# Will this change to a Trainium2 kernel pass its check?

The kernel runs 3 model parts in a row (qwen306, citri, f5) on the 8 cores of one Trainium2 chip. It is written with Tile and Bass and kept as a source tree under src/, which a build step joins into one file. The check builds it, runs it in the instruction-level simulator with the race detector on, and compares the outputs with a reference. The source before the change passes.

## The change

~~~diff
--- a/src/citri/gate.py
+++ b/src/citri/gate.py
@@ -1,5 +1,5 @@
 from concourse import mybir
-from src.common.exchange import all_gather
+from src.common.exchange import to_zero
 from src.common.order import Section
 from src.citri.config import COLS, CT, POSITIONS
 from src.citri.halo import blank_outside
@@ -53,7 +53,11 @@
         s.act.need(s.pe(m))
         m = s.act(nc.scalar.copy(t["y1n"][0:88, :], ar.bank16(0)[0:88, 0:768]))
         s.ends_at(m, t["y1n"], t["y1T"], c.ident, ar.psum[0])
-    all_gather(k, t["y1all"][0:88], t["y1n"][0:88, :], "R p f -> S p R f")
-    nc.sync.dma_start(out=out[0:512, :].rearrange("(r t) d -> t r d", t=64), in_=t["y1all"][0:64])
-    nc.sync.dma_start(out=out[512:640, :].rearrange("(r t) d -> t r d", t=16), in_=t["y1all"][72:88])
+    to_zero(k, t["y1all"][0:88], t["y1n"][0:88, :])
+    with k.tc.If(nc.sync.partition_id() == 0):
+        for r0, all8 in ((0, t["y1n"][:].unsqueeze(1)), (1, t["y1all"][:, 1:8])):
+            r1 = r0 + all8.shape[1]
+            for first, n, slot in ((0, 64, 0), (512, 16, 72)):
+                rows = out[first + n * r0 : first + n * r1, :]
+                nc.sync.dma_start(out=rows.rearrange("(r t) d -> t r d", t=n), in_=all8[slot : slot + n])
 
--- a/src/f5/mlp.py
+++ b/src/f5/mlp.py
@@ -1,5 +1,5 @@
 from concourse import mybir
-from src.common.exchange import all_gather
+from src.common.exchange import to_zero
 from src.common.order import Section
 from src.f5.config import GATE_A, GATE_M, HT, KT, SHIFT_M
 from src.f5.norm import modulated
@@ -65,7 +65,9 @@
         s.ends_at(last, f["hid"])
         s.ends_at(out, f["y2n"], f["y2T"], ar.psum[3], ar.psum[2], ar.psum[0], c.ident)
 def send_out(k):
-    f, out = k.f, k.outs[2]
-    all_gather(k, f["y2all"][:], f["y2n"][:], "R p f -> S p R f")
-    k.nc.sync.dma_start(out=out[:, :].rearrange("(r t) d -> t r d", t=64), in_=f["y2all"][:])
+    nc, f, out = k.nc, k.f, k.outs[2]
+    to_zero(k, f["y2all"][:], f["y2n"][:])
+    with k.tc.If(nc.sync.partition_id() == 0):
+        nc.sync.dma_start(out=out[0:64, :], in_=f["y2n"][:])
+        nc.sync.dma_start(out=out[64:512, :].rearrange("(r t) d -> t r d", t=64), in_=f["y2all"][:, 1:8])
 
~~~

## Review

The diff swaps all_gather for to_zero in src/citri/gate.py and src/f5/mlp.py and puts the output DMAs under a core-0 condition. Where are to_zero, all_gather and the tiles y1all, y1n, y2all and y2n defined and used in src/?

~~~text
$ grep -rnE 'to_zero|all_gather|y1all|y1n|y2all|y2n' src
src/citri/mix.py:2:from src.common.exchange import all_gather
src/citri/mix.py:104:    all_gather(k, t["parts"][:], t["part"][:], "R p f -> S p R f")
src/citri/gate.py:2:from src.common.exchange import all_gather
src/citri/gate.py:54:        m = s.act(nc.scalar.copy(t["y1n"][0:88, :], ar.bank16(0)[0:88, 0:768]))
src/citri/gate.py:55:        s.ends_at(m, t["y1n"], t["y1T"], c.ident, ar.psum[0])
src/citri/gate.py:56:    all_gather(k, t["y1all"][0:88], t["y1n"][0:88, :], "R p f -> S p R f")
src/citri/gate.py:57:    nc.sync.dma_start(out=out[0:512, :].rearrange("(r t) d -> t r d", t=64), in_=t["y1all"][0:64])
src/citri/gate.py:58:    nc.sync.dma_start(out=out[512:640, :].rearrange("(r t) d -> t r d", t=16), in_=t["y1all"][72:88])
src/citri/plan.py:30:    "y1n": (22880, [P, 768], BF16),
src/citri/plan.py:31:    "y1all": (24416, [P, 8, 768], BF16),
src/citri/halo.py:2:from src.common.exchange import all_gather
src/citri/halo.py:15:    all_gather(k, t["eA"][:, 1:17, :].rearrange("p (a r) x -> p a r x", a=2), t["eS"][:], "R p a x -> S p a R x")
src/qwen306/mlp.py:3:from src.common.exchange import to_zero
src/qwen306/mlp.py:62:    to_zero(k, q["y0all"][:], q["y0n"][:])
src/common/exchange.py:8:def all_gather(k, out, src, pattern):
src/common/exchange.py:12:def to_zero(k, out, src):
src/f5/mlp.py:2:from src.common.exchange import all_gather
src/f5/mlp.py:59:        out = s.act(nc.scalar.copy(f["y2n"][:], ar.bank16(7)[0:64, :]))
src/f5/mlp.py:66:        s.ends_at(out, f["y2n"], f["y2T"], ar.psum[3], ar.psum[2], ar.psum[0], c.ident)
src/f5/mlp.py:69:    all_gather(k, f["y2all"][:], f["y2n"][:], "R p f -> S p R f")
src/f5/mlp.py:70:    k.nc.sync.dma_start(out=out[:, :].rearrange("(r t) d -> t r d", t=64), in_=f["y2all"][:])
src/f5/setup.py:2:from src.common.exchange import all_gather
src/f5/setup.py:56:    all_gather(k, f["mod"][:].rearrange("p (r f) -> p r f", r=8), f["modS"][:], "R p f -> S p R f")
src/f5/plan.py:38:    "y2n": (19456, [64, 1024], BF16),
src/f5/plan.py:39:    "y2all": (24416, [64, 8, 1024], BF16),
src/f5/attention.py:2:from src.common.exchange import all_gather, all_to_all
src/f5/attention.py:19:    all_gather(k, f["hA"][:].rearrange("p r k t -> p r (k t)"), f["hS"][:].rearrange("p k t -> p (k t)"), "R p f -> S p R f")
~~~

The grep places both helpers at lines 8 and 12 of src/common/exchange.py, and shows to_zero already in use at line 62 of src/qwen306/mlp.py. What do to_zero and all_gather send, which cores receive, and which semaphores and queues do they use?

~~~text
$ cat -n src/common/exchange.py | sed -n '1,60p'
1	from concourse import mybir
2	from concourse.replica_groups import CoreAddress, get_dma_mask_from_physical, logical_to_physical_core_id
3	ALL = [list(range(8))]
4	def all_to_all(k, pairs, pattern):
5	    with k.tc.collective(replica_groups=ALL, shared_outs=[out for out, _ in pairs], sems=1) as cc:
6	        inc = sum(cc.remote_dma_broadcast_einops(out, src, remote_sem=cc.sems[0], rearrange=pattern) for out, src in pairs)
7	        cc.wait_inc(cc.sems[0], inc, acquire=[out for out, _ in pairs])
8	def all_gather(k, out, src, pattern):
9	    with k.tc.collective(replica_groups=ALL, shared_outs=[out], sems=1) as cc:
10	        inc = cc.remote_dma_broadcast_einops(out, src, remote_sem=cc.sems[0], repeat=pattern)
11	        cc.wait_inc(cc.sems[0], inc, acquire=[out])
12	def to_zero(k, out, src):
13	    with k.tc.collective(replica_groups=ALL, shared_outs=[out], sems=1, stream="out") as cc:
14	        for arm in k.tc.SwitchCoreId([mybir.EngineType.Pool]):
15	            rank = arm.logical % 8
16	            me, zero = arm.pa.phys, logical_to_physical_core_id(arm.logical - rank, arm.node_id_4)
17	            if rank:
18	                mask = get_dma_mask_from_physical(me, zero)
19	                to = CoreAddress.from_physical(zero)
20	                cc.remote_dma(out[:, rank], src, remote_sem=cc.sems[0], pid=to.pnc, routing_id=to.rid, dma_engine_mask=mask)
21	            else:
22	                got = sum(get_dma_mask_from_physical(logical_to_physical_core_id(arm.logical + r, arm.node_id_4), zero).bit_count() for r in range(1, 8))
23	                cc.wait_entry_barrier(synchronizes=[out])
24	                cc.wait_inc(cc.sems[0], got, acquire=[out])
~~~

In lines 12 to 24 ranks 1 to 7 send into slot rank of rank 0 from Pool, rank 0 calls wait_entry_barrier and wait_inc, and slot 0 stays unwritten; the stream is named "out". In what order does src/main.py run turn_out, the two send_out functions and the other phases?

~~~text
$ cat -n src/main.py | sed -n '1,80p'
1	from contextlib import ExitStack
2	from src.common.exchange import all_to_all
3	from src.common.kit import Kit
4	from src.citri import plan as cplan
5	from src.citri.gate import gate, turn_out
6	from src.citri.halo import edges
7	from src.citri.mix import mix
8	from src.f5 import plan as fplan
9	from src.f5.attention import attention as f5_attention, enter as f5_enter
10	from src.f5.mlp import mlp as f5_mlp, send_out as f5_send_out
11	from src.f5.setup import modulation
12	from src.qwen306 import plan as qplan
13	from src.qwen306.attention import attention
14	from src.qwen306.mlp import mlp, send_out
15	from src.qwen306.oproj import oproj, own_x
16	from src.qwen306.qkv import qkv
17	from src.qwen306.start import start, vectors
18	EIGHT = ("core_a", "core_b", "hbm")
19	def input_shard_spec():
20	    spec = {f"qwen306_w_{n}": (None, EIGHT) for n in "qkv"}
21	    spec |= {f"f5_w_{n}": (None, EIGHT) for n in ("q", "k", "v", "mod")}
22	    return spec | {f"f5_b_{n}": (EIGHT,) for n in ("q", "k", "v", "mod")}
23	def tile_stack_qwen306_citri_f5_kernel(tc, ins, outs):
24	    with ExitStack() as stack:
25	        k = Kit(tc, ins, outs, stack)
26	        k.q = k.arena.plan(qplan.TABLE, "q")
27	        k.t = k.arena.plan(cplan.TABLE, "c")
28	        k.stream.plan(qplan.loads(ins))
29	        k.stream.plan(cplan.loads(ins))
30	        k.f = k.arena.plan(fplan.TABLE, "f")
31	        k.stream.plan(fplan.loads(ins))
32	        start(k)
33	        qkv(k)
34	        own_x(k)
35	        k.stream.fill("up5")
36	        vectors(k)
37	        attention(k)
38	        all_to_all(k, [(k.q["mixA"][:, h].rearrange("p r h t -> p r (h t)"), k.q["mixS"][:, h].rearrange("p s h t -> p s (h t)")) for h in range(2)], "R p S f -> S p R f")
39	        oproj(k)
40	        k.stream.fill("down3")
41	        mlp(k)
42	        k.stream.fill("fwo0")
43	        edges(k)
44	        send_out(k)
45	        mix(k, 0)
46	        gate(k, 0)
47	        mix(k, 1)
48	        modulation(k)
49	        gate(k, 1)
50	        f5_enter(k)
51	        turn_out(k)
52	        f5_attention(k)
53	        f5_mlp(k)
54	        f5_send_out(k)
~~~

src/main.py runs turn_out at line 51, before f5_attention, f5_mlp and f5_send_out. The first grep showed users of the exchange helpers but not the remaining collectives. Which lines of src/ open a collective, a stream or an If, and which call the functions turn_out and send_out?

~~~text
$ grep -rnE 'collective|stream=|tc\.If|turn_out|send_out|SwitchCoreId|partition_id|all_to_all|gpsimd' src
src/citri/mix.py:12:            m = s.pool(k.nc.gpsimd.tensor_scalar(out=k.t[f"dg{b}"][:, i, :], in0=k.consts.ident[:], scalar1=k.consts.col(f"taps{b}", i), scalar2=None, op0=ALU.mult))
src/citri/gate.py:48:def turn_out(k):
src/citri/halo.py:6:    k.pid = nc.vector.partition_id()
src/main.py:2:from src.common.exchange import all_to_all
src/main.py:5:from src.citri.gate import gate, turn_out
src/main.py:10:from src.f5.mlp import mlp as f5_mlp, send_out as f5_send_out
src/main.py:14:from src.qwen306.mlp import mlp, send_out
src/main.py:38:        all_to_all(k, [(k.q["mixA"][:, h].rearrange("p r h t -> p r (h t)"), k.q["mixS"][:, h].rearrange("p s h t -> p s (h t)")) for h in range(2)], "R p S f -> S p R f")
src/main.py:44:        send_out(k)
src/main.py:51:        turn_out(k)
src/main.py:54:        f5_send_out(k)
src/qwen306/mlp.py:60:def send_out(k):
src/qwen306/mlp.py:63:    with k.tc.If(nc.sync.partition_id() == 0):
src/qwen306/qkv.py:47:                rstd[i] = s.pool(nc.gpsimd.tensor_tensor(out=rx[:, i : i + 1], in0=ex[:, i : i + 1], in1=c.minus_half[:], op=ALU.pow))
src/qwen306/qkv.py:67:                m = s.pool(nc.gpsimd.tensor_tensor(out=ssh[:, i, :], in0=ssh[:, i, :], in1=c.minus_half[:].to_broadcast([128, 3]), op=ALU.pow))
src/qwen306/oproj.py:8:    pid = nc.sync.partition_id()
src/common/norm.py:17:    m = s.pool(nc.gpsimd.tensor_tensor(out=rs[0:n, :], in0=rs[0:n, :], in1=c.minus_half[0:n, :], op=ALU.pow))
src/common/order.py:23:        self.pool = Lane(nc.gpsimd, kit.sems["pool"])
src/common/consts.py:29:        ident = s.pool(nc.gpsimd.affine_select(out=self.ident[:], in_=self.ident[:], pattern=[[-1, P]], compare_op=ALU.not_equal, fill=1.0, base=0, channel_multiplier=1))
src/common/consts.py:31:        mask = s.pool(nc.gpsimd.affine_select(out=self.mask[:], in_=self.mask[:], pattern=[[-1, P]], compare_op=ALU.is_ge, fill=FAR, base=0, channel_multiplier=1))
src/common/exchange.py:4:def all_to_all(k, pairs, pattern):
src/common/exchange.py:5:    with k.tc.collective(replica_groups=ALL, shared_outs=[out for out, _ in pairs], sems=1) as cc:
src/common/exchange.py:9:    with k.tc.collective(replica_groups=ALL, shared_outs=[out], sems=1) as cc:
src/common/exchange.py:13:    with k.tc.collective(replica_groups=ALL, shared_outs=[out], sems=1, stream="out") as cc:
src/common/exchange.py:14:        for arm in k.tc.SwitchCoreId([mybir.EngineType.Pool]):
src/f5/mlp.py:67:def send_out(k):
src/f5/setup.py:8:    a = s.pool(nc.gpsimd.memset(f["turn"][:], 0.0))
src/f5/setup.py:9:    b = s.pool(nc.gpsimd.memset(f["spread"][:], 0.0))
src/f5/setup.py:13:        turn = s.pool(nc.gpsimd.affine_select(out=half, in_=half, pattern=[[-2, 64]], compare_op=ALU.not_equal, fill=fill, base=odd - 1, channel_multiplier=1))
src/f5/setup.py:15:    spread = s.pool(nc.gpsimd.affine_select(out=wide, in_=wide, pattern=[[0, 2], [-1, 32], [0, 2]], compare_op=ALU.not_equal, fill=1.0, base=0, channel_multiplier=1))
src/f5/attention.py:2:from src.common.exchange import all_gather, all_to_all
src/f5/attention.py:93:    all_to_all(k, [(f["mA"][:], f["mS"][:])], "R p S t -> S p R t")
~~~

The citri and f5 plans start y1all and y2all at the same 24416; the first to_zero fills y0all from y0n in a third plan. At which offsets does the qwen306 plan place its tiles, y0n and y0all among them?

~~~text
$ grep -rnE '^    "|TABLE' src/qwen306/plan.py
3:TABLE = {
5:    "xT": (16384, [P, 2, 8, 128], BF16),
6:    "ropeA": (20480, [P, 8, 2, 128], BF16),
7:    "ropeB": (24576, [P, 8, 2, 128], BF16),
8:    "cos": (32768, [P, 8, 64], BF16),
9:    "sin": (33792, [P, 8, 64], BF16),
10:    "gain": (35840, [P, 256], BF16),
11:    "qk": (36864, [P, 2, 384], BF16),
12:    "t1": (38400, [P, 2, 384], BF16),
13:    "t2": (39936, [P, 2, 384], BF16),
14:    "rop": (41472, [P, 2, 384], BF16),
15:    "junkx": (43008, [P, 1024], BF16),
16:    "junk": (28672, [P, 2, 384], BF16),
17:    "stat": (45056, [P, 128], F32),
18:    "qkT": (45568, [P, 3, 1024], BF16),
19:    "V": (51712, [P, 8, 128], BF16),
20:    "prob": (0, [P, 2, 2, 1024], BF16),
21:    "probT": (8192, [P, 2, 2048], BF16),
22:    "mixS": (53760, [P, 2, 8, 2, 64], BF16),
23:    "mixA": (57856, [P, 2, 8, 2, 64], BF16),
24:    "xo": (61952, [P, 1024], BF16),
25:    "xoT": (64000, [P, 8, 128], BF16),
26:    "x2T": (0, [P, 8, 128], F32),
27:    "sqT": (16384, [P, 8, 128], BF16),
28:    "h2T": (18432, [P, 8, 128], BF16),
29:    "hidT": (20480, [P, 24, 128], BF16),
30:    "sil": (26624, [P, 2, 512], F32),
31:    "rb": (30720, [P, 128], F32),
32:    "y0T": (31232, [P, 8, 128], BF16),
33:    "y0n": (33280, [P, 1024], BF16),
34:    "y0all": (36864, [P, 8, 1024], BF16),
~~~

y1all 24416 to 36704 (8*768*2) covers y0n 33280 to 35328, so the order of the collectives matters. The stream named "out" in line 13 of src/common/exchange.py needs its definition. Which lines of lib/concourse/tile.py give a stream or the entry barrier of tc.collective its rules?

~~~text
$ grep -rnE 'def (collective|wait_entry_barrier|remote_dma|wait_inc|_entry_barrier[a-z_]*|SwitchCoreId)\b|[Ss]treams? (of|is|shares|orders)|same stream|`stream`' lib/concourse/tile.py
(library or docs, not printed)
~~~

The grep pointed to lib/concourse/tile.py lines 2266 to 2365 for the collective, line 1200 for the barrier and line 1987 for a test on the stream. What rules do lines 2300 to 2379 set for the stream, the entry barrier and the semaphores of two collectives on one stream?

~~~text
$ cat -n lib/concourse/tile.py | sed -n '2300,2379p'
(library or docs, not printed)
~~~

How do lines 606 to 685 of lib/concourse/tile.py describe the shared token and semaphores of a stream?

~~~text
$ cat -n lib/concourse/tile.py | sed -n '606,685p'
(library or docs, not printed)
~~~

By tile.py lines 618 to 620, collectives alike in replica groups, stream and alternate_barrier_sems use the same barrier semaphores (with the flag, two sets in turn; those kept by an entry aside); lines 2363 to 2367 want the flag where a body's transfers leave some cores of a group untied to others. to_zero does not pass it. Hazards: early barrier-semaphore counts on stream "out"; y1all over y0n; y2all over y1all and y0all; slot reuse. Which lines of lib/concourse/tile.py deal with alternate_barrier_sems and the allocation?

~~~text
$ grep -rnE 'alternate_barrier_sems|tie every|ties every|_opened_by_token|collective_sems_ring|num_collective|collective_ring' lib/concourse/tile.py
(library or docs, not printed)
~~~

The last grep pointed to lib/concourse/tile.py lines 2398 and 2417 for the allocation. How do lines 2394 to 2473 choose ring slots, and what does the ready signal of a second collective on stream "out" wait for?

~~~text
$ cat -n lib/concourse/tile.py | sed -n '2394,2473p'
(library or docs, not printed)
~~~

By tile.py lines 2422 to 2425 a ready signal is held until announced arrivals have come in, both for its own ring slots and for those of its key's last collective, save any which that one settled. Lines 2394 to 2473 stop before the signal itself. How do lines 2474 to 2553 issue the ready signal and build the wait that counts it, and with which priority and dependencies?

~~~text
$ cat -n lib/concourse/tile.py | sed -n '2474,2553p'
(library or docs, not printed)
~~~

tile.py lines 2481 to 2492 issue the first ready signal at high priority, with the shared buffers as its release (outside HBM pairs), the issue-order token and the slots to wait for, those of the key's previous collective among them. Which lines of lib/concourse/tile.py state how many slots the ring has?

~~~text
$ grep -rnE 'num_coll|n_coll|collective_sem_count|collective_slots|(ring|slots).*(default|four|two|eight|[0-9]+ (slots|semaphores))|_collective_slot_ids|coll.*: int = [0-9]' lib/concourse/tile.py
(library or docs, not printed)
~~~

tile.py line 1478 sets a default of 8 slots. Counting the helpers' uses in src/main.py order gives ten collectives, so with that default turn_out takes slot 8 and f5_send_out slot 2.

## Verdict

1. The change puts turn_out and f5_send_out on to_zero, so stream "out" carries three collectives instead of one.
2. Before, both were all_gather on the default stream: each core received from each peer before its next ready signal on that stream.
3. In to_zero (exchange.py 12-24) ranks 1-7 receive no data. By tile.py 618-620 the three, alike in replica groups, stream and alternate_barrier_sems and without an entry, use one set of barrier semaphores, and 2363-2367 asks for alternate_barrier_sems when a body's transfers leave some cores of a group untied to others. Line 13 does not pass it.
4. The ready signal is high priority (2481-2492) and waits for shared_outs, its slots and those of its key's previous collective. Eight ring slots by default (1478): turn_out, eighth, and f5_send_out, tenth, take slots 8 and 2, the latter last used by edges, before the first to_zero. Neither slot ties the cores after the preceding to_zero.
5. One rank can likely signal the next barrier while another still waits for the last; an early signal may stand in for a missing one. The schedule was not seen: order on Pool behind a default-stream wait could close this, so it is weighed as open and likely to fire.
6. Bytes: y1all (24416 to 36704) covers y0n (33280 to 35328). shared_outs goes into the signal's release (2429-2492), which likely covers local reads.
7. Slot 0 is unwritten; the new DMAs take rank 0 from y1n and y2n.
8. Semaphore race weighs most.

Forecast: semaphore race.

## The check

~~~text
tile_stack_qwen306_citri_f5.py: 27 modules, 1302 lines
E   concourse.bass_interp.WorkerRaceCondition: Worker process crashed during simulation: 1 (exit code 1), 2 (exit code 1), 4 (exit code 1), 5 (exit code 1), 6 (exit code 1), 7 (exit code 1)
E   Worker 1 raised bass_rust.SemaphoreRace: core 1 (I-5087) increments semaphore 254:monotonic_254 from 32 to 34 and is ordered neither after Pool (I-3854)'s wait for it >= 32 nor after core 0 (I-3847) (incremented it to 18), core 6 (I-3847) (incremented it to 20), core 1 (I-3847) (incremented it to 22), core 5 (I-3847) (incremented it to 24), core 3 (I-3847) (incremented it to 26), core 4 (I-3847) (incremented it to 28), core 2 (I-3847) (incremented it to 30), core 7 (I-3847) (incremented it to 32), which that wait counted: on hardware it may land first and be what that wait saw instead.
E   (The other workers' errors are in this exception's `raised`, and on stderr.)
1 failed
~~~

## Finding the cause

The detector reported a semaphore race: I-5087 increments semaphore 254 from 32 to 34, unordered with the Pool wait I-3854 for 32. Which lines of the failed check's output name the instructions I-5087, I-3854 and I-3847 or their source lines?

~~~text
$ grep -rnE 'I-5087|I-3854|I-3847' check.log
31:bass_rust.SemaphoreRace: core 1 (I-5087) increments semaphore 254:monotonic_254 from 34 to 36 and is ordered neither after Pool (I-3852)'s wait for it >= 32 nor after core 4 (I-3847) (incremented it to 18), core 6 (I-3847) (incremented it to 20), core 1 (I-3847) (incremented it to 22), core 5 (I-3847) (incremented i
47:bass_rust.SemaphoreRace: core 1 (I-5087) increments semaphore 254:monotonic_254 from 34 to 36 and is ordered neither after Pool (I-3858)'s wait for it >= 32 nor after core 3 (I-3847) (incremented it to 18), core 6 (I-3847) (incremented it to 20), core 1 (I-3847) (incremented it to 22), core 5 (I-3847) (incremented i
63:bass_rust.SemaphoreRace: core 1 (I-5087) increments semaphore 254:monotonic_254 from 32 to 34 and is ordered neither after Pool (I-3854)'s wait for it >= 32 nor after core 0 (I-3847) (incremented it to 18), core 6 (I-3847) (incremented it to 20), core 1 (I-3847) (incremented it to 22), core 5 (I-3847) (incremented i
79:bass_rust.SemaphoreRace: core 1 (I-5087) increments semaphore 254:monotonic_254 from 34 to 36 and is ordered neither after Pool (I-3853)'s wait for it >= 32 nor after core 5 (I-3847) (incremented it to 18), core 6 (I-3847) (incremented it to 20), core 1 (I-3847) (incremented it to 22), core 3 (I-3847) (incremented i
93:bass_rust.SemaphoreRace: Pool (I-3850) waits for semaphore $254 monotonic_254 >= 32, which can be met by core 6 (I-3847) (incremented it to 18), core 1 (I-3847) (incremented it to 20), core 5 (I-3847) (incremented it to 22), core 3 (I-3847) (incremented it to 24), core 4 (I-3847) (incremented it to 26), core 2 (I-38
109:bass_rust.SemaphoreRace: core 4 (I-5087) increments semaphore 254:monotonic_254 from 34 to 36 and is ordered neither after Pool (I-3856)'s wait for it >= 32 nor after core 1 (I-3847) (incremented it to 18), core 6 (I-3847) (incremented it to 20), core 5 (I-3847) (incremented it to 22), core 3 (I-3847) (incremented 
124:E   Worker 1 raised bass_rust.SemaphoreRace: core 1 (I-5087) increments semaphore 254:monotonic_254 from 32 to 34 and is ordered neither after Pool (I-3854)'s wait for it >= 32 nor after core 0 (I-3847) (incremented it to 18), core 6 (I-3847) (incremented it to 20), core 1 (I-3847) (incremented it to 22), core 5 (I
~~~

Besides the log's instruction names, the remedy of two semaphore sets needs its rules. What do lines 1853 to 1930 of lib/concourse/tile.py, to which an earlier grep pointed, do with alternate_barrier_sems on a named stream?

~~~text
$ cat -n lib/concourse/tile.py | sed -n '1853,1930p'
(library or docs, not printed)
~~~

Line 1998 of the same file was a hit of the earlier grep. Which limits or refusals do lines 1975 to 2010 carry?

~~~text
$ cat -n lib/concourse/tile.py | sed -n '1975,2010p'
(library or docs, not printed)
~~~

The printed messages show several cores raising the race on I-5087 against the counts up to 32 but no source lines. tile.py line 1892 gives two sets to a collective with the flag and no entry, and lines 2413 to 2421 one token for both. Where does lib/concourse allocate barrier semaphores?

~~~text
$ grep -rnE '_get_or_alloc_barrier_monotonic_sems|SETS_IN_TURN|reserve_barrier|barrier_monotonic' lib/concourse
(library or docs, not printed)
~~~

The failing core's report may hold more detail. What do lines 85 to 126 of check.log say on the wait that increments of I-5087 can meet?

~~~text
$ cat -n check.log | sed -n '85,126p'
93	bass_rust.SemaphoreRace: Pool (I-3850) waits for semaphore $254 monotonic_254 >= 32, which can be met by core 6 (I-3847) (incremented it to 18), core 1 (I-3847) (incremented it to 20), core 5 (I-3847) (incremented it to 22), core 3 (I-3847) (incremented it to 24), core 4 (I-3847) (incremented it to 26), core 2 (I-3847) (incremented it to 28), core 0 (I-3847) (incremented it to 30), core 7 (I-3847) (incremented it to 32) and also by core 4 (I-3847) (incremented it to 26), core 2 (I-3847) (incremented it to 28), core 0 (I-3847) (incremented it to 30), core 7 (I-3847) (incremented it to 32), core 1 (I-5087) (incremented it to 34), core 4 (I-5087) (incremented it to 36), core 5 (I-5087) (incremented it to 38), core 3 (I-5087) (incremented it to 40): on hardware the wait may pass after either.
94	Worker 2 failed:
109	bass_rust.SemaphoreRace: core 4 (I-5087) increments semaphore 254:monotonic_254 from 34 to 36 and is ordered neither after Pool (I-3856)'s wait for it >= 32 nor after core 1 (I-3847) (incremented it to 18), core 6 (I-3847) (incremented it to 20), core 5 (I-3847) (incremented it to 22), core 3 (I-3847) (incremented it to 24), core 4 (I-3847) (incremented it to 26), core 2 (I-3847) (incremented it to 28), core 0 (I-3847) (incremented it to 30), core 7 (I-3847) (incremented it to 32), which that wait counted: on hardware it may land first and be what that wait saw instead.
123	E   concourse.bass_interp.WorkerRaceCondition: Worker process crashed during simulation: 1 (exit code 1), 2 (exit code 1), 4 (exit code 1), 5 (exit code 1), 6 (exit code 1), 7 (exit code 1)
124	E   Worker 1 raised bass_rust.SemaphoreRace: core 1 (I-5087) increments semaphore 254:monotonic_254 from 32 to 34 and is ordered neither after Pool (I-3854)'s wait for it >= 32 nor after core 0 (I-3847) (incremented it to 18), core 6 (I-3847) (incremented it to 20), core 1 (I-3847) (incremented it to 22), core 5 (I-3847) (incremented it to 24), core 3 (I-3847) (incremented it to 26), core 4 (I-3847) (incremented it to 28), core 2 (I-3847) (incremented it to 30), core 7 (I-3847) (incremented it to 32), which that wait counted: on hardware it may land first and be what that wait saw instead.
125	E   (The other workers' errors are in this exception's `raised`, and on stderr.)
~~~

Lines 93 and 124 show rounds ending at 32, with I-5087 as the next round; the grep pointed to bass.py lines 1720 to 1785. What limits does the allocation of two barrier sets meet there?

~~~text
$ cat -n lib/concourse/bass.py | sed -n '1716,1790p'
(library or docs, not printed)
~~~

bass.py lines 1720 to 1772 allocate sets by key and count; those lines gave no fixed limit. tile.py lines 2413 to 2421 choose the token before the turn, so both sets keep one issue order. Does the check pass when to_zero takes its barrier semaphores in turn?

Line 93 of check.log: the Pool wait I-3850 for semaphore 254 to reach 32 can be met by eight I-3847 increments, from 18 to 32, or partly by I-5087 of the following round. The per-core wait numbers likely are the arms of to_zero in src/common/exchange.py, the second round being turn_out and the third f5_send_out. Ranks 1 to 7 receive no data there, so a core that has passed its second wait and sent may signal the third round while a peer still lacks a second-round signal. Both rounds share one semaphore, as line 13 takes no alternate sets. The calls of to_zero in src/citri/gate.py and src/f5/mlp.py set it off. With two sets in turn, a third-round signal follows that core's second wait, which needs every peer's second signal, issued behind its first-round work.

~~~diff
--- a/src/common/exchange.py
+++ b/src/common/exchange.py
@@ -10,7 +10,7 @@
         inc = cc.remote_dma_broadcast_einops(out, src, remote_sem=cc.sems[0], repeat=pattern)
         cc.wait_inc(cc.sems[0], inc, acquire=[out])
 def to_zero(k, out, src):
-    with k.tc.collective(replica_groups=ALL, shared_outs=[out], sems=1, stream="out") as cc:
+    with k.tc.collective(replica_groups=ALL, shared_outs=[out], sems=1, stream="out", alternate_barrier_sems=True) as cc:
         for arm in k.tc.SwitchCoreId([mybir.EngineType.Pool]):
             rank = arm.logical % 8
             me, zero = arm.pa.phys, logical_to_physical_core_id(arm.logical - rank, arm.node_id_4)
~~~

The kernel likely passes: the rounds of stream "out" alternate between two semaphores, so a third-round signal no longer meets a second-round wait, and first and third rounds are tied by the second. The remaining risk is another hazard that the early stop hid, such as an unordered access to y1all or y2all.

~~~text
tile_stack_qwen306_citri_f5.py: 27 modules, 1302 lines
Relative error of output 0 in the simulator: 2.983e-03
Relative error of output 1 in the simulator: 3.465e-03
Relative error of output 2 in the simulator: 4.288e-03
1 passed
~~~

## Why

The change puts turn_out (src/citri/gate.py) and send_out (src/f5/mlp.py) on to_zero, so stream "out" carries three collectives. In to_zero (src/common/exchange.py) ranks 1 to 7 send to rank 0 and receive no data, so no data arrival there holds back their next barrier signal. The check raised SemaphoreRace: Pool's wait I-3850 for semaphore 254 to reach 32 could be met by I-3847's eight increments, or with I-5087's in place of some. These are likely the rounds of turn_out and f5_send_out; the printed messages give no source lines. Adding alternate_barrier_sems=True alone made the check pass; no run tried either new use by itself.

In these runs, one to_zero on "out" held without that flag, three failed without it, and three held with it.

Read before the verdict: src/common/exchange.py:1-60, src/main.py:1-80, lib/concourse/tile.py:2300-2379, lib/concourse/tile.py:606-685, lib/concourse/tile.py:2394-2473, lib/concourse/tile.py:2474-2553.
